# Will this change to a Trainium2 kernel pass its check?

The kernel runs 3 model parts in a row (gptneo, yuan, nllbd) on the 8 cores of one Trainium2 chip. It is written with Tile and Bass and kept as a source tree under src/, which a build step joins into one file. The check builds it, runs it in the instruction-level simulator with the race detector on, and compares the outputs with a reference. The source before the change passes.

## The change

~~~diff
--- a/src/common/exchange.py
+++ b/src/common/exchange.py
@@ -3,8 +3,10 @@
 LANDING = ["g_got", "y0", "y_mix", "y1", "n_got", "n_mixes", "n_parts", "y2"]
 def opened(core, slots):
     return core.tc.collective(replica_groups=[list(range(8))], sems=len(slots), shared_outs=[core.mem[n] for n in LANDING])
-def gather(core, out, own, arrived, sent, pattern):
-    core.cc.remote_dma_broadcast_einops(out, own, remote_sem=core.slot[arrived], local_sem=core.slot[sent], repeat=pattern)
-def scatter(core, out, parts, arrived, sent, pattern, sizes):
-    core.cc.remote_dma_broadcast_einops(out, parts, remote_sem=core.slot[arrived], local_sem=core.slot[sent], rearrange=pattern, sizes=sizes)
+def gather(core, out, own, arrived, sent):
+    slot = core.slot
+    core.cc.remote_dma_broadcast_einops(out, own, remote_sem=slot[arrived], local_sem=slot[sent], repeat="R p f -> S p R f")
+def scatter(core, out, parts, arrived, sent):
+    slot = core.slot
+    core.cc.remote_dma_broadcast_einops(out, parts, remote_sem=slot[arrived], local_sem=slot[sent], rearrange="R p S f -> S p R f")
 
--- /dev/null
+++ b/src/common/products.py
@@ -0,0 +1,10 @@
+def chain(core, acc, pairs, start=True, stop=True):
+    n = len(pairs)
+    for i, (a, b) in enumerate(pairs):
+        x = core.nc.tensor.matmul(acc, a, b, start=start and i == 0, stop=stop and i == n - 1)
+    return x
+def row(core, acc, bias, stop=False):
+    return core.nc.tensor.matmul(acc, core.mem["ones"][0:1, :], bias, start=True, stop=stop)
+def add(core, acc, terms, start=False, stop=False):
+    return chain(core, acc, [(core.mem["ident"], t) for t in terms], start, stop)
+
--- /dev/null
+++ b/src/common/softmax.py
@@ -0,0 +1,10 @@
+from src.common.types import ACT, ALU
+def exponentials(core, out, scores, shift, scale, total):
+    return core.nc.scalar.activation(out, scores, ACT.Exp, bias=shift, scale=scale, accum_out=total)
+def shares(core, parts, total, inverse, sem, at):
+    dve, s = core.nc.vector, core.sem[sem]
+    dve.reciprocal(inverse, total).then_inc(s, 1)
+    dve.wait_ge(s, at + 1)
+    for out, values in parts:
+        dve.tensor_scalar(out, values, inverse, None, ALU.mult).then_inc(s, 1)
+
--- /dev/null
+++ b/src/gptneo/config.py
@@ -0,0 +1,6 @@
+WIDTH = 2048
+HIDDEN = 8192 // 8
+EPS = 1e-5
+BLOCKS = WIDTH // 128
+UNITS = HIDDEN // 128
+
--- a/src/gptneo/norm.py
+++ b/src/gptneo/norm.py
@@ -2,12 +2,13 @@
 from src.common.norm import row_stats
 from src.common.types import ALU
 from src.common.vectors import ROWS, first
+from src.gptneo.config import EPS, WIDTH
 def run(core):
     nc, mem, sem = core.nc, core.mem, core.sem
     pe, act, dve = nc.tensor, nc.scalar, nc.vector
     small, xn = mem["small"], mem["g_xn"]
     dve.wait_ge(sem["g_in"], 16)
-    row_stats(core, mem["g_x"], 2048, 1e-5, small[:, 0:24], small[:, 24:26], small[:, 26:28], "g_norm", 0)
+    row_stats(core, mem["g_x"], WIDTH, EPS, small[:, 0:24], small[:, 24:26], small[:, 26:28], "g_norm", 0)
     dve.wait_ge(sem["g_norm"], 4)
     dve.tensor_scalar(xn, mem["g_x"], small[:, 24:25], small[:, 27:28], ALU.subtract, ALU.mult).then_inc(sem["g_xn"], 1)
     vectors.turn(core)
--- a/src/gptneo/reduce.py
+++ b/src/gptneo/reduce.py
@@ -1,24 +1,22 @@
+from src.common import products
+from src.common.exchange import ARRIVED, gather, scatter
 from src.common.vectors import WIDTHS, first
-from src.common.exchange import ARRIVED, gather, scatter
 def send_parts(core):
     sem, pool = core.sem, core.nc.gpsimd
     pool.wait_ge(sem["g_pa"], 2)
     pool.wait_ge(sem["g_pv"], 2)
-    scatter(core, core.mem["g_got"], core.mem["g_part"], "g_parts", "sent", "R p S f -> S p R f", None)
+    scatter(core, core.mem["g_got"], core.mem["g_part"], "g_parts", "sent")
 def run(core):
     nc, mem, sem = core.nc, core.mem, core.sem
     pe, dve, pool = nc.tensor, nc.vector, nc.gpsimd
-    acc, y0_own, y0 = mem["g_y0"], mem["y0_own"], mem["y0"]
+    acc, at = mem["g_y0"], first(WIDTHS, "gptneo_b_down")
     pe.wait_ge(sem["g_own"], 1)
-    at = first(WIDTHS, "gptneo_b_down")
-    pe.matmul(acc, mem["ident"], mem["x_own"], start=True, stop=False)
-    pe.matmul(acc, mem["ones"][0:1, :], mem["brow"][0:1, at : at + 256], start=False, stop=False)
+    products.row(core, acc, mem["brow"][0:1, at : at + 256])
+    products.add(core, acc, [mem["x_own"]])
     pe.wait_ge(sem["g_parts"], ARRIVED)
-    for r in range(8):
-        i = pe.matmul(acc, mem["ident"], mem["g_got"][:, r], start=False, stop=r == 7)
-    i.then_inc(sem["g_y0p"], 1)
+    products.add(core, acc, [mem["g_got"][:, r] for r in range(8)], stop=True).then_inc(sem["g_y0p"], 1)
     dve.wait_ge(sem["g_y0p"], 1)
-    dve.tensor_copy(y0_own, acc).then_inc(sem["g_y0"], 1)
+    dve.tensor_copy(mem["y0_own"], acc).then_inc(sem["g_y0"], 1)
     pool.wait_ge(sem["g_y0"], 1)
-    gather(core, y0, y0_own, "g_y0_all", "sent", "R p f -> S p R f")
+    gather(core, mem["y0"], mem["y0_own"], "g_y0_all", "sent")
 
--- a/src/nllbd/attend.py
+++ b/src/nllbd/attend.py
@@ -1,22 +1,7 @@
-from src.common.types import ACT, ALU, FREE
 from src.common.exchange import gather
-BLOCKS = (1, 3)
-FLIPPED = (2, 1)
-def queries(core, i):
-    nc, mem, sem = core.nc, core.mem, core.sem
-    pe, act, dve = nc.tensor, nc.scalar, nc.vector
-    if i == 0:
-        pe.wait_ge(sem["mask"], 2)
-        for h in range(2):
-            pe.matmul(mem[f"n_sc{h}"][:, :128], mem["ident"], mem["mask"], start=True, stop=False)
-    pe.wait_ge(sem["n_post"], (2, 6)[i])
-    for b, bank in ((0, "n_qp"), (1, "n_kp"))[: FLIPPED[i]]:
-        pe.transpose(mem[bank], mem["n_out"][:, 128 * b : 128 * b + 128], mem["ident"]).then_inc(sem["n_flip"], 1)
-    act.wait_ge(sem["n_flip"], 2 * i + 1)
-    act.activation(mem["n_qT"], mem["n_qp"], ACT.Copy, scale=0.125).then_inc(sem["n_flipe"], 1)
-    if i == 0:
-        dve.wait_ge(sem["n_flip"], 2)
-        dve.tensor_copy(mem["n_kT"], mem["n_kp"]).then_inc(sem["n_flipe"], 1)
+from src.common.softmax import exponentials, shares
+from src.common.types import FREE
+from src.nllbd.config import BLOCKS
 def run(core, i):
     nc, mem, sem = core.nc, core.mem, core.sem
     pe, act, dve, pool = nc.tensor, nc.scalar, nc.vector, nc.gpsimd
@@ -33,12 +18,11 @@
         dve.reduce_max(small[:, 32 + h : 33 + h], mem[f"n_sc{h}"][:, :n], FREE, negate=True).then_inc(sem["n_max"], 1)
     for h in range(2):
         act.wait_ge(sem["n_max"], 2 * i + h + 1)
-        act.activation(mem["n_p"][:, h, :n], mem[f"n_sc{h}"][:, :n], ACT.Exp, bias=small[:, 32 + h : 33 + h], accum_out=small[:, 34 + h : 35 + h]).then_inc(sem["n_exp"], 1)
+        exponentials(core, mem["n_p"][:, h, :n], mem[f"n_sc{h}"][:, :n], small[:, 32 + h : 33 + h], 1.0, small[:, 34 + h : 35 + h]).then_inc(sem["n_exp"], 1)
     for h in range(2):
         dve.wait_ge(sem["n_exp"], 2 * i + h + 1)
-        dve.reciprocal(small[:, 36 + h : 37 + h], small[:, 34 + h : 35 + h]).then_inc(sem["n_prob"], 1)
-        dve.wait_ge(sem["n_prob"], 4 * i + 2 * h + 1)
-        dve.tensor_scalar(mem["n_pb"][:, h, :n], mem["n_p"][:, h, :n], small[:, 36 + h : 37 + h], None, ALU.mult).then_inc(sem["n_prob"], 1)
+        part = (mem["n_pb"][:, h, :n], mem["n_p"][:, h, :n])
+        shares(core, [part], small[:, 34 + h : 35 + h], small[:, 36 + h : 37 + h], "n_prob", 4 * i + 2 * h)
         pe.wait_ge(sem["n_prob"], 4 * i + 2 * h + 2)
         for c in range(BLOCKS[i]):
             x = pe.transpose(mem[f"n_pt{h}"][:, c, :], mem["n_pb"][:, h, 128 * c : 128 * c + 128], mem["ident"])
@@ -59,5 +43,5 @@
         act.wait_ge(sem["sent"], 96)
     act.copy(mem["n_mix_own"], mem["n_mx"]).then_inc(sem["n_mixe"], 1)
     pool.wait_ge(sem["n_mixe"], i + 1)
-    gather(core, mem["n_mixes"], mem["n_mix_own"], ("n_mix_a", "n_mix_c")[i], "sent", "R p f -> S p R f")
+    gather(core, mem["n_mixes"], mem["n_mix_own"], ("n_mix_a", "n_mix_c")[i], "sent")
 
--- /dev/null
+++ b/src/nllbd/config.py
@@ -0,0 +1,12 @@
+EPS = 1e-5
+SCALE = 0.125
+SITES = ("a", "c", "m")
+WIDTH = {"a": 384, "c": 128, "m": 512}
+COL = {"a": 0, "c": 384, "m": 512}
+BIAS = {"a": "nllbd_b_q", "c": "nllbd_b_cq", "m": "nllbd_b_up"}
+PIECES = (((0, 256), (256, 384)), ((0, 128),), ((0, 256), (256, 512)))
+POSTS = (0, 4, 6, 10)
+US = (0, 2, 3)
+BLOCKS = (1, 3)
+BEFORE = (3, 5, 8)
+
--- a/src/nllbd/ffn.py
+++ b/src/nllbd/ffn.py
@@ -1,7 +1,6 @@
-from src.common.exchange import ARRIVED, gather, scatter
+from src.common.exchange import scatter
 from src.common.stream import RING, RING_NAMES
 from src.common.types import ACT, ALU
-from src.common.vectors import WIDTHS, first
 from src.nllbd.plan import W_DOWN
 def run(core):
     nc, mem, sem = core.nc, core.mem, core.sem
@@ -30,24 +29,5 @@
     dve.tensor_copy(part[:, 512:1024], mem["n_dn1"]).then_inc(sem["n_dnv"], 1)
     pool.wait_ge(sem["n_dna"], 1)
     pool.wait_ge(sem["n_dnv"], 1)
-    scatter(core, mem["n_parts"], mem["n_part"], "n_parts", "sent", "R p S f -> S p R f", None)
-def reduce(core):
-    nc, mem, sem = core.nc, core.mem, core.sem
-    pe, dve, pool = nc.tensor, nc.vector, nc.gpsimd
-    acc, at = mem["n_y"], first(WIDTHS, "nllbd_b_down")
-    pe.wait_ge(sem["n_xc"], 4)
-    pe.matmul(acc, mem["ones"][0:1, :], mem["brow"][0:1, at : at + 128], start=True, stop=False)
-    pe.matmul(acc, mem["ident"], mem["n_x_bf"], start=False, stop=False)
-    pe.wait_ge(sem["n_x"], 2)
-    pe.matmul(acc, mem["ident"], mem["n_x_lo"], start=False, stop=False)
-    pe.wait_ge(sem["n_parts"], ARRIVED)
-    for r in range(8):
-        x = pe.matmul(acc, mem["ident"], mem["n_parts"][:, r, :], start=False, stop=r == 7)
-    x.then_inc(sem["n_y2"], 1)
-    dve.wait_ge(sem["n_y2"], 1)
-    dve.tensor_copy(mem["n_y2_own"], acc).then_inc(sem["n_y2e"], 1)
-    pool.wait_ge(sem["n_y2e"], 1)
-    gather(core, mem["y2"], mem["n_y2_own"], "n_y2_all", "sent", "R p f -> S p R f")
-    dve.wait_ge(sem["n_y2_all"], ARRIVED)
-    pool.wait_ge(sem["sent"], 176)
+    scatter(core, mem["n_parts"], mem["n_part"], "n_parts", "sent")
 
--- a/src/nllbd/norm.py
+++ b/src/nllbd/norm.py
@@ -1,7 +1,7 @@
+from src.common import products
 from src.common.exchange import ARRIVED, gather
 from src.common.types import ACT, ALU, F32
-from src.nllbd.plan import COL, SITES, WIDTH
-BEFORE = (3, 5, 7)
+from src.nllbd.config import BEFORE, COL, EPS, PIECES, POSTS, SITES, US, WIDTH
 def send(core, i, x, x_bf):
     nc, mem, sem = core.nc, core.mem, core.sem
     pe, act, dve, pool = nc.tensor, nc.scalar, nc.vector, nc.gpsimd
@@ -17,10 +17,7 @@
     dve.bn_stats(pay.bitcast(F32)[:, 64:70], x).then_inc(sem["n_pay"], 1)
     pool.wait_ge(sem["n_paye"], i + 1)
     pool.wait_ge(sem["n_pay"], i + 1)
-    gather(core, mem["n_got"].bitcast(F32), pay.bitcast(F32), f"n_pay_{SITES[i]}", "sent", "R p f -> S p R f")
-PIECES = (((0, 256), (256, 384)), ((0, 128),), ((0, 256), (256, 512)))
-POSTS = (0, 4, 6, 10)
-US = (0, 2, 3)
+    gather(core, mem["n_got"].bitcast(F32), pay.bitcast(F32), f"n_pay_{SITES[i]}", "sent")
 def project(core, i):
     nc, mem, sem = core.nc, core.mem, core.sem
     pe, dve, pool = nc.tensor, nc.vector, nc.gpsimd
@@ -30,16 +27,14 @@
     dve.wait_ge(sem[f"n_pay_{site}"], ARRIVED)
     dve.bn_aggr(small[:, 16:18], got.bitcast(F32)[:, :, 64:70]).then_inc(sem["n_stat"], 1)
     dve.wait_ge(sem["n_stat"], 3 * i + 1)
-    dve.tensor_scalar(small[:, 18:19], small[:, 17:18], 1e-5, None, ALU.add).then_inc(sem["n_stat"], 1)
+    dve.tensor_scalar(small[:, 18:19], small[:, 17:18], EPS, None, ALU.add).then_inc(sem["n_stat"], 1)
     pool.wait_ge(sem["n_stat"], 3 * i + 2)
     pool.tensor_tensor(small[:, 19:20], small[:, 18:19], mem["half"], ALU.pow).then_inc(sem["n_stat"], 1)
     pe.wait_ge(sem[f"n_pay_{site}"], ARRIVED)
     dve.wait_ge(sem["n_rowe"], 2 * i + 2)
     for j, (a, b) in enumerate(PIECES[i]):
         at = POSTS[i] + 2 * j
-        for r in range(8):
-            x = pe.matmul(u[j][:, : b - a], got[:, r, 0:128], w[:, r, a:b], start=r == 0, stop=r == 7)
-        x.then_inc(sem["n_u"], 1)
+        products.chain(core, u[j][:, : b - a], [(got[:, r, 0:128], w[:, r, a:b]) for r in range(8)]).then_inc(sem["n_u"], 1)
         dve.wait_ge(sem["n_u"], US[i] + j + 1)
         dve.scalar_tensor_tensor(z[:, a:b], rows[:, 0, a:b], small[:, 16:17], u[j][:, : b - a], ALU.mult, ALU.subtract, reverse1=True).then_inc(sem["n_post"], 1)
         dve.wait_ge(sem["n_post"], at + 1)
--- a/src/nllbd/plan.py
+++ b/src/nllbd/plan.py
@@ -1,16 +1,13 @@
 from src.common.exchange import ARRIVED
+from src.nllbd.config import SITES
 from src.yuan.plan import NEXT, SOURCES
 SEMS = ["n_rows", "n_rowe", "n_mem", "n_meme", "n_pay", "n_payt", "n_paye", "n_payc", "n_stat", "n_u", "n_post"]
 SEMS += ["n_flip", "n_flipe", "n_sc", "n_max", "n_exp", "n_prob", "n_pt", "n_pte", "n_ptv", "n_mix", "n_mixe", "n_x", "n_xc", "n_xs"]
 SEMS += ["n_ht", "n_hida", "n_hidv", "n_dn", "n_dna", "n_dnv", "n_y2", "n_y2e"]
-SITES = ("a", "c", "m")
 SLOTS = [f"n_pay_{s}" for s in SITES] + ["n_mix_a", "n_mix_c", "n_parts", "n_y2_all"]
 MEM, W_CK, W_CV = (SOURCES + i for i in range(3))
 W_QKV, W_CQ = NEXT, NEXT + 4
 W_O, W_UP, W_CO, W_DOWN = (NEXT + i for i in (5, 6, 7, 8))
-WIDTH = {"a": 384, "c": 128, "m": 512}
-COL = {"a": 0, "c": 384, "m": 512}
-BIAS = {"a": "nllbd_b_q", "c": "nllbd_b_cq", "m": "nllbd_b_up"}
 def rows(core, n):
     return core.ins["nllbd_w_" + n][:, :].rearrange("(r p) n -> p r n", p=128)
 def sources(core):
--- a/src/nllbd/prepare.py
+++ b/src/nllbd/prepare.py
@@ -1,6 +1,7 @@
 from src.common.stream import RING, RING_NAMES
 from src.common.vectors import ROWS, WIDTHS, first
-from src.nllbd.plan import BIAS, COL, SITES, W_CQ, W_QKV, W_UP, WIDTH
+from src.nllbd.config import BIAS, COL, SITES, WIDTH
+from src.nllbd.plan import W_CQ, W_QKV, W_UP
 VECTORS = [(f"nllbd_g_{s}", f"nllbd_b_{s}") for s in SITES]
 def row(core, i, j):
     pe, act, mem, sem = core.nc.tensor, core.nc.scalar, core.mem, core.sem
--- /dev/null
+++ b/src/nllbd/queries.py
@@ -0,0 +1,19 @@
+from src.common.types import ACT
+from src.nllbd.config import SCALE
+FLIPPED = (2, 1)
+def run(core, i):
+    nc, mem, sem = core.nc, core.mem, core.sem
+    pe, act, dve = nc.tensor, nc.scalar, nc.vector
+    if i == 0:
+        pe.wait_ge(sem["mask"], 2)
+        for h in range(2):
+            pe.matmul(mem[f"n_sc{h}"][:, :128], mem["ident"], mem["mask"], start=True, stop=False)
+    pe.wait_ge(sem["n_post"], (2, 6)[i])
+    for b, bank in ((0, "n_qp"), (1, "n_kp"))[: FLIPPED[i]]:
+        pe.transpose(mem[bank], mem["n_out"][:, 128 * b : 128 * b + 128], mem["ident"]).then_inc(sem["n_flip"], 1)
+    act.wait_ge(sem["n_flip"], 2 * i + 1)
+    act.activation(mem["n_qT"], mem["n_qp"], ACT.Copy, scale=SCALE).then_inc(sem["n_flipe"], 1)
+    if i == 0:
+        dve.wait_ge(sem["n_flip"], 2)
+        dve.tensor_copy(mem["n_kT"], mem["n_kp"]).then_inc(sem["n_flipe"], 1)
+
--- /dev/null
+++ b/src/nllbd/reduce.py
@@ -0,0 +1,21 @@
+from src.common import products
+from src.common.exchange import ARRIVED, gather
+from src.common.vectors import WIDTHS, first
+def run(core):
+    nc, mem, sem = core.nc, core.mem, core.sem
+    pe, dve, pool = nc.tensor, nc.vector, nc.gpsimd
+    acc, at = mem["n_y"], first(WIDTHS, "nllbd_b_down")
+    pe.wait_ge(sem["n_xc"], 4)
+    products.row(core, acc, mem["brow"][0:1, at : at + 128])
+    products.add(core, acc, [mem["n_x_bf"]])
+    pe.wait_ge(sem["n_x"], 2)
+    products.add(core, acc, [mem["n_x_lo"]])
+    pe.wait_ge(sem["n_parts"], ARRIVED)
+    products.add(core, acc, [mem["n_parts"][:, r, :] for r in range(8)], stop=True).then_inc(sem["n_y2"], 1)
+    dve.wait_ge(sem["n_y2"], 1)
+    dve.tensor_copy(mem["n_y2_own"], acc).then_inc(sem["n_y2e"], 1)
+    pool.wait_ge(sem["n_y2e"], 1)
+    gather(core, mem["y2"], mem["n_y2_own"], "n_y2_all", "sent")
+    dve.wait_ge(sem["n_y2_all"], ARRIVED)
+    pool.wait_ge(sem["sent"], 176)
+
--- a/src/nllbd/residual.py
+++ b/src/nllbd/residual.py
@@ -1,3 +1,4 @@
+from src.common import products
 from src.common.exchange import ARRIVED
 from src.common.stream import RING, RING_NAMES
 from src.common.types import ALU
@@ -6,21 +7,15 @@
 def add(core, i):
     nc, mem, sem = core.nc, core.mem, core.sem
     pe, act, dve = nc.tensor, nc.scalar, nc.vector
-    acc, at = mem["n_y"], first(WIDTHS, ("nllbd_b_o", "nllbd_b_co")[i])
+    acc, load, at = mem["n_y"], (W_O, W_CO)[i], first(WIDTHS, ("nllbd_b_o", "nllbd_b_co")[i])
     pe.wait_ge(sem["n_xc"], 2 * i)
-    pe.matmul(acc, mem["ones"][0:1, :], mem["brow"][0:1, at : at + 128], start=True, stop=False)
-    if i == 0:
-        pe.matmul(acc, mem["ident"], mem["y1_own"][:, 0:128], start=False, stop=False)
-    else:
-        pe.wait_ge(sem["n_x"], 1)
-        pe.matmul(acc, mem["ident"], mem["n_x_bf"], start=False, stop=False)
-        pe.matmul(acc, mem["ident"], mem["n_x_lo"], start=False, stop=False)
-    load = (W_O, W_CO)[i]
+    products.row(core, acc, mem["brow"][0:1, at : at + 128])
+    pe.wait_ge(sem["n_x"], i)
+    products.add(core, acc, [mem["y1_own"][:, 0:128]] if i == 0 else [mem["n_x_bf"], mem["n_x_lo"]])
     pe.wait_ge(sem[RING_NAMES[load % RING]], 16 * (load // RING + 1))
     pe.wait_ge(sem[("n_mix_a", "n_mix_c")[i]], ARRIVED)
-    for r in range(8):
-        x = pe.matmul(acc, mem["n_mixes"][:, r, :], mem[("n_w_o", "n_w_co")[i]][:, r, :], start=False, stop=r == 7)
-    x.then_inc(sem["n_xs"], 1)
+    w = mem[("n_w_o", "n_w_co")[i]]
+    products.chain(core, acc, [(mem["n_mixes"][:, r, :], w[:, r, :]) for r in range(8)], start=False).then_inc(sem["n_xs"], 1)
     act.wait_ge(sem["n_xs"], i + 1)
     act.copy(mem["n_x_bf"], acc).then_inc(sem["n_xc"], 1)
     dve.wait_ge(sem["n_xc"], 2 * i + 1)
--- a/src/schedule.py
+++ b/src/schedule.py
@@ -1,9 +1,10 @@
 from src.common import consts, exchange, stream, vectors, warm
 from src.gptneo import down, norm, reduce, up
 from src.gptneo import plan as gptneo
-from src.nllbd import attend, ffn, prepare, residual, sources
+from src.nllbd import attend, ffn, prepare, queries, residual, sources
 from src.nllbd import norm as norms
 from src.nllbd import plan as nllbd
+from src.nllbd import reduce as total
 from src.yuan import keys, output, project, rotary, scores, softmax, values
 from src.yuan import plan as yuan
 SEMS = consts.NAMES + stream.RING_NAMES + vectors.NAMES + gptneo.SEMS + yuan.SEMS + nllbd.SEMS
@@ -60,7 +61,7 @@
     stream.issue(core, core.nc.scalar, nllbd.late(core, "a"), nllbd.W_O)
     prepare.row(core, 0, 1)
     norms.project(core, 0)
-    attend.queries(core, 0)
+    queries.run(core, 0)
     attend.run(core, 0)
     prepare.row(core, 1, 0)
     prepare.row(core, 1, 1)
@@ -71,7 +72,7 @@
     stream.issue(core, core.nc.scalar, nllbd.late(core, "c"), nllbd.W_CO)
     sources.values(core)
     norms.project(core, 1)
-    attend.queries(core, 1)
+    queries.run(core, 1)
     attend.run(core, 1)
     prepare.row(core, 2, 0)
     warm.run(core, 1, "warm", w)
@@ -84,5 +85,5 @@
     norms.project(core, 2)
     ffn.run(core)
     warm.run(core, 9, "n_rowp", w)
-    ffn.reduce(core)
+    total.run(core)
 
--- /dev/null
+++ b/src/yuan/config.py
@@ -0,0 +1,6 @@
+WIDTH = 2048
+BLOCKS = WIDTH // 128
+EPS = 1e-6
+SCALE = 0.088388348
+SETS, GROUPS, PAIRS = 2, 32, 4
+
--- a/src/yuan/output.py
+++ b/src/yuan/output.py
@@ -1,4 +1,5 @@
 import concourse.bass as bass
+from src.common import products
 from src.common.exchange import ARRIVED, gather
 from src.common.stream import RING, RING_NAMES
 from src.yuan.plan import W_O
@@ -17,14 +18,12 @@
     pe.wait_ge(sem["y_soft"], 16)
     pe.wait_ge(sem["n_ptv"], c)
     pe.wait_ge(sem["y_res"], 1)
-    pe.matmul(acc, mem["ident"], mem["y0_res"][:, c, :], start=True, stop=False)
+    products.add(core, acc, [mem["y0_res"][:, c, :]], start=True)
     pe.wait_ge(sem["y_mixes"], ARRIVED)
-    for k in range(16):
-        i = pe.matmul(acc, mix[:, k // 2, k % 2, :], w[:, k, :], start=False, stop=k == 15)
-    i.then_inc(sem["y_out"], 1)
+    products.chain(core, acc, [(mix[:, k // 2, k % 2, :], w[:, k, :]) for k in range(16)], start=False).then_inc(sem["y_out"], 1)
     dve.wait_ge(sem["y_out"], c + 1)
     dve.tensor_copy(mem["y1_own"][:, 128 * c : 128 * c + 128], acc).then_inc(sem["y_y1"], 1)
 def spread(core):
     core.nc.gpsimd.wait_ge(core.sem["y_y1"], 2)
-    gather(core, core.mem["y1"], core.mem["y1_own"], "y_y1_all", "sent", "R p f -> S p R f")
+    gather(core, core.mem["y1"], core.mem["y1_own"], "y_y1_all", "sent")
 
--- a/src/yuan/project.py
+++ b/src/yuan/project.py
@@ -1,8 +1,9 @@
-from src.common import flip
+from src.common import flip, products
 from src.common.exchange import ARRIVED
 from src.common.stream import RING, RING_NAMES
 from src.common.types import ACT, ALU
 from src.common.vectors import ROWS, first
+from src.yuan.config import BLOCKS, EPS, WIDTH
 from src.yuan.plan import W_QKV
 def run(core):
     nc, mem, sem = core.nc, core.mem, core.sem
@@ -13,7 +14,7 @@
     act.wait_ge(sem["g_y0_all"], ARRIVED)
     act.activation(mem["y_sq"], y0, ACT.Square, accum_out=small[:, 0:1]).then_inc(sem["y_norm"], 1)
     dve.wait_ge(sem["y_norm"], 1)
-    dve.tensor_scalar(small[:, 1:2], small[:, 0:1], 1.0 / 2048, 1e-6, ALU.mult, ALU.add).then_inc(sem["y_norm"], 1)
+    dve.tensor_scalar(small[:, 1:2], small[:, 0:1], 1.0 / WIDTH, EPS, ALU.mult, ALU.add).then_inc(sem["y_norm"], 1)
     pool.wait_ge(sem["y_norm"], 2)
     pool.tensor_tensor(small[:, 2:3], small[:, 1:2], mem["half"], ALU.pow).then_inc(sem["y_norm"], 1)
     for i in (W_QKV, W_QKV + 1):
@@ -22,12 +23,8 @@
     pe.wait_ge(sem["y_hTa"], 2)
     pe.wait_ge(sem["y_hTv"], 2)
     qk, v = mem["y_qk"].rearrange("p a b c -> p (a b c)"), mem["y_v"]
-    for k in range(16):
-        i = pe.matmul(qk, y0T[:, k, :], w[:, k, 0:2, :].rearrange("p a n -> p (a n)"), start=k == 0, stop=k == 15)
-    i.then_inc(sem["y_proj"], 1)
+    products.chain(core, qk, [(y0T[:, k, :], w[:, k, 0:2, :].rearrange("p a n -> p (a n)")) for k in range(BLOCKS)]).then_inc(sem["y_proj"], 1)
     i = W_QKV + 2
     pe.wait_ge(sem[RING_NAMES[i % RING]], 16 * (i // RING + 1))
-    for k in range(16):
-        i = pe.matmul(v, y0T[:, k, :], w[:, k, 2, :], start=k == 0, stop=k == 15)
-    i.then_inc(sem["y_proj"], 1)
+    products.chain(core, v, [(y0T[:, k, :], w[:, k, 2, :]) for k in range(BLOCKS)]).then_inc(sem["y_proj"], 1)
 
--- a/src/yuan/softmax.py
+++ b/src/yuan/softmax.py
@@ -1,5 +1,6 @@
-from src.common.types import ACT, ALU, FREE
-SCALE = 0.088388348
+from src.common.softmax import exponentials, shares
+from src.common.types import ALU, FREE
+from src.yuan.config import SCALE
 def run(core, s):
     nc, mem, sem = core.nc, core.mem, core.sem
     act, dve = nc.scalar, nc.vector
@@ -17,12 +18,9 @@
     dve.wait_ge(soft, at + 2)
     dve.tensor_scalar(small[:, 5:6], small[:, 4:5], -SCALE, None, ALU.mult).then_inc(soft, 1)
     act.wait_ge(soft, at + 3)
-    act.activation(p[:, 0:129], row[:, 0:129], ACT.Exp, bias=small[:, 5:6], scale=SCALE, accum_out=small[:, 6:7]).then_inc(sem["y_exp"], 1)
+    exponentials(core, p[:, 0:129], row[:, 0:129], small[:, 5:6], SCALE, small[:, 6:7]).then_inc(sem["y_exp"], 1)
     dve.wait_ge(sem["y_exp"], s + 1)
-    dve.reciprocal(small[:, 7:8], small[:, 6:7]).then_inc(soft, 1)
-    dve.wait_ge(soft, at + 4)
-    dve.tensor_scalar(pb, p[:, 0:128], small[:, 7:8], None, ALU.mult).then_inc(soft, 1)
-    dve.tensor_scalar(small[:, 8:9], p[:, 128:129], small[:, 7:8], None, ALU.mult).then_inc(soft, 1)
+    shares(core, [(pb, p[:, 0:128]), (small[:, 8:9], p[:, 128:129])], small[:, 6:7], small[:, 7:8], "y_soft", at + 3)
     dve.wait_ge(soft, at + 5)
     dve.transpose(pt.rearrange("p j g -> p (j g)"), pb).then_inc(soft, 1)
     dve.wait_ge(soft, at + 7)
--- a/src/yuan/values.py
+++ b/src/yuan/values.py
@@ -26,5 +26,5 @@
 def send(core):
     core.nc.gpsimd.wait_ge(core.sem["y_mix"], 2)
     own = core.mem["y_mix_own"].rearrange("p h b -> p (h b)")
-    gather(core, core.mem["y_mix"].rearrange("p r h b -> p r (h b)"), own, "y_mixes", "sent", "R p f -> S p R f")
+    gather(core, core.mem["y_mix"].rearrange("p r h b -> p r (h b)"), own, "y_mixes", "sent")
 
~~~

## Review

The change moves BEFORE in src/nllbd/norm.py from (3, 5, 7) to (3, 5, 8), reorders the bias and residual products, and adds a wait on n_x in the residual. Which waits does BEFORE feed in src/nllbd/norm.py?

~~~text
$ cat -n src/nllbd/norm.py | sed -n '1,60p'
1	from src.common.exchange import ARRIVED, gather
2	from src.common.types import ACT, ALU, F32
3	from src.nllbd.plan import COL, SITES, WIDTH
4	BEFORE = (3, 5, 7)
5	def send(core, i, x, x_bf):
6	    nc, mem, sem = core.nc, core.mem, core.sem
7	    pe, act, dve, pool = nc.tensor, nc.scalar, nc.vector, nc.gpsimd
8	    pay = mem["n_pay"]
9	    for eng in (pe, dve):
10	        eng.wait_ge(*((sem["y_y1"], 1) if i == 0 else (sem["n_xc"], 2 * i - (eng is pe))))
11	    for eng in (act, dve):
12	        eng.wait_ge(sem["sent"], 16 * BEFORE[i])
13	    pe.transpose(mem["n_payp"], x_bf, mem["ident"]).then_inc(sem["n_payt"], 1)
14	    act.wait_ge(sem["gown"], 1)
15	    act.wait_ge(sem["n_payt"], i + 1)
16	    act.activation(pay[:, 0:128], mem["n_payp"], ACT.Copy, scale=mem["gown"][:, i : i + 1]).then_inc(sem["n_paye"], 1)
17	    dve.bn_stats(pay.bitcast(F32)[:, 64:70], x).then_inc(sem["n_pay"], 1)
18	    pool.wait_ge(sem["n_paye"], i + 1)
19	    pool.wait_ge(sem["n_pay"], i + 1)
20	    gather(core, mem["n_got"].bitcast(F32), pay.bitcast(F32), f"n_pay_{SITES[i]}", "sent", "R p f -> S p R f")
21	PIECES = (((0, 256), (256, 384)), ((0, 128),), ((0, 256), (256, 512)))
22	POSTS = (0, 4, 6, 10)
23	US = (0, 2, 3)
24	def project(core, i):
25	    nc, mem, sem = core.nc, core.mem, core.sem
26	    pe, dve, pool = nc.tensor, nc.vector, nc.gpsimd
27	    site = SITES[i]
28	    got, small, u, z = mem["n_got"], mem["small"], (mem["n_u0"], mem["n_u1"]), mem["n_z"]
29	    w, rows = mem[("n_w_qkv", "n_w_cq", "n_w_up")[i]], mem["n_rows"][:, :, COL[site] : COL[site] + WIDTH[site]]
30	    dve.wait_ge(sem[f"n_pay_{site}"], ARRIVED)
31	    dve.bn_aggr(small[:, 16:18], got.bitcast(F32)[:, :, 64:70]).then_inc(sem["n_stat"], 1)
32	    dve.wait_ge(sem["n_stat"], 3 * i + 1)
33	    dve.tensor_scalar(small[:, 18:19], small[:, 17:18], 1e-5, None, ALU.add).then_inc(sem["n_stat"], 1)
34	    pool.wait_ge(sem["n_stat"], 3 * i + 2)
35	    pool.tensor_tensor(small[:, 19:20], small[:, 18:19], mem["half"], ALU.pow).then_inc(sem["n_stat"], 1)
36	    pe.wait_ge(sem[f"n_pay_{site}"], ARRIVED)
37	    dve.wait_ge(sem["n_rowe"], 2 * i + 2)
38	    for j, (a, b) in enumerate(PIECES[i]):
39	        at = POSTS[i] + 2 * j
40	        for r in range(8):
41	            x = pe.matmul(u[j][:, : b - a], got[:, r, 0:128], w[:, r, a:b], start=r == 0, stop=r == 7)
42	        x.then_inc(sem["n_u"], 1)
43	        dve.wait_ge(sem["n_u"], US[i] + j + 1)
44	        dve.scalar_tensor_tensor(z[:, a:b], rows[:, 0, a:b], small[:, 16:17], u[j][:, : b - a], ALU.mult, ALU.subtract, reverse1=True).then_inc(sem["n_post"], 1)
45	        dve.wait_ge(sem["n_post"], at + 1)
46	        dve.wait_ge(sem["n_stat"], 3 * i + 3)
47	        dve.scalar_tensor_tensor(mem["n_out"][:, a:b], z[:, a:b], small[:, 19:20], rows[:, 1, a:b], ALU.mult, ALU.add).then_inc(sem["n_post"], 1)
~~~

BEFORE feeds the waits of the scalar and vector engines on sent at lines 11-12 of src/nllbd/norm.py, 16 times the entry. Hazards to settle: the raised wait may block, the start flags may change values, and the n_x wait may block. What order do the sends and the residual products have in src/schedule.py, which decides the counts on sent and n_x?

~~~text
$ cat -n src/schedule.py | sed -n '1,80p'
1	from src.common import consts, exchange, stream, vectors, warm
2	from src.gptneo import down, norm, reduce, up
3	from src.gptneo import plan as gptneo
4	from src.nllbd import attend, ffn, prepare, residual, sources
5	from src.nllbd import norm as norms
6	from src.nllbd import plan as nllbd
7	from src.yuan import keys, output, project, rotary, scores, softmax, values
8	from src.yuan import plan as yuan
9	SEMS = consts.NAMES + stream.RING_NAMES + vectors.NAMES + gptneo.SEMS + yuan.SEMS + nllbd.SEMS
10	SLOTS = exchange.SLOTS + gptneo.SLOTS + yuan.SLOTS + nllbd.SLOTS
11	def run(core):
12	    gptneo.load_input(core)
13	    vectors.load(core)
14	    mem, sync = core.mem, core.nc.sync
15	    stream.issue(core, sync, gptneo.stream(core), gptneo.UP)
16	    stream.issue(core, sync, yuan.stream(core, sync.partition_id(), nllbd.sources(core), nllbd.projections(core)), gptneo.END)
17	    consts.build(core)
18	    pid = core.nc.gpsimd.partition_id()
19	    norm.run(core)
20	    gptneo.own_input(core, pid)
21	    vectors.own_gains(core, pid)
22	    consts.build_late(core)
23	    up.run(core)
24	    vectors.spread_turns(core)
25	    down.run(core)
26	    reduce.send_parts(core)
27	    keys.transpose(core, range(0, 8))
28	    reduce.run(core)
29	    output.residual(core, pid)
30	    keys.transpose(core, range(8, 16))
31	    warm.run(core, 16, "y_sc0", mem["y_k0"][:, 0, :])
32	    project.run(core)
33	    rotary.turn(core)
34	    rotary.flip(core)
35	    for n in range(16, 32):
36	        scores.cached(core, 0, [2 * n - 32, 2 * n - 31])
37	        keys.transpose(core, [n])
38	    scores.new(core)
39	    rotary.expand(core, 1)
40	    softmax.run(core, 0)
41	    scores.cached(core, 1, range(16))
42	    softmax.new_value(core, 0)
43	    sources.flip(core)
44	    scores.cached(core, 1, range(16, 32))
45	    sources.keys(core)
46	    values.run(core, 0, range(2))
47	    softmax.run(core, 1)
48	    values.close(core, 0)
49	    softmax.new_value(core, 1)
50	    values.run(core, 1, range(3))
51	    values.close(core, 1)
52	    values.send(core)
53	    prepare.row(core, 0, 0)
54	    warm.run(core, 3, "warm", core.mem["y_v1"][:, 0, :])
55	    output.run(core, 0)
56	    norms.send(core, 0, core.mem["y1_own"][:, 0:128], core.mem["y1_own"][:, 0:128])
57	def decode(core):
58	    mem = core.mem
59	    w = mem["n_w_qkv"].rearrange("p r n -> p (r n)")[:, 0:512]
60	    stream.issue(core, core.nc.scalar, nllbd.late(core, "a"), nllbd.W_O)
61	    prepare.row(core, 0, 1)
62	    norms.project(core, 0)
63	    attend.queries(core, 0)
64	    attend.run(core, 0)
65	    prepare.row(core, 1, 0)
66	    prepare.row(core, 1, 1)
67	    output.run(core, 1)
68	    residual.add(core, 0)
69	    norms.send(core, 1, mem["n_x"], mem["n_x_bf"])
70	    residual.keep(core, 0)
71	    stream.issue(core, core.nc.scalar, nllbd.late(core, "c"), nllbd.W_CO)
72	    sources.values(core)
73	    norms.project(core, 1)
74	    attend.queries(core, 1)
75	    attend.run(core, 1)
76	    prepare.row(core, 2, 0)
77	    warm.run(core, 1, "warm", w)
78	    residual.add(core, 1)
79	    norms.send(core, 2, mem["n_x"], mem["n_x_bf"])
80	    output.spread(core)
~~~

Lines 79-80 of src/schedule.py place norms.send for site 2 ahead of output.spread. The raised wait may need a later send. Which lines of src issue a remote transfer or call gather or scatter at all, so that the list of senders on sent is complete?

~~~text
$ grep -rnE 'remote_dma|gather\(|scatter\(|core\.cc|collective|ARRIVED =|slot\b|SLOTS' src
src/main.py:19:    with exchange.opened(core, schedule.SLOTS) as cc:
src/main.py:20:        core.open(cc, schedule.SLOTS)
src/main.py:26:        cc.wait_inc(core.slot["y_y1_all"], exchange.ARRIVED, acquire=[mem["y1"]])
src/gptneo/reduce.py:7:    scatter(core, core.mem["g_got"], core.mem["g_part"], "g_parts", "sent", "R p S f -> S p R f", None)
src/gptneo/reduce.py:23:    gather(core, y0, y0_own, "g_y0_all", "sent", "R p f -> S p R f")
src/gptneo/plan.py:3:SLOTS = ["g_parts", "g_y0_all"]
src/nllbd/norm.py:20:    gather(core, mem["n_got"].bitcast(F32), pay.bitcast(F32), f"n_pay_{SITES[i]}", "sent", "R p f -> S p R f")
src/nllbd/plan.py:7:SLOTS = [f"n_pay_{s}" for s in SITES] + ["n_mix_a", "n_mix_c", "n_parts", "n_y2_all"]
src/nllbd/ffn.py:33:    scatter(core, mem["n_parts"], mem["n_part"], "n_parts", "sent", "R p S f -> S p R f", None)
src/nllbd/ffn.py:50:    gather(core, mem["y2"], mem["n_y2_own"], "n_y2_all", "sent", "R p f -> S p R f")
src/nllbd/attend.py:62:    gather(core, mem["n_mixes"], mem["n_mix_own"], ("n_mix_a", "n_mix_c")[i], "sent", "R p f -> S p R f")
src/schedule.py:10:SLOTS = exchange.SLOTS + gptneo.SLOTS + yuan.SLOTS + nllbd.SLOTS
src/common/core.py:8:        self.cc, self.slot = cc, dict(zip(slots, cc.sems))
src/common/core.py:9:        self.sem |= {n: c.sem for n, c in self.slot.items()}
src/common/exchange.py:1:SLOTS = ["sent"]
src/common/exchange.py:2:ARRIVED = 16
src/common/exchange.py:5:    return core.tc.collective(replica_groups=[list(range(8))], sems=len(slots), shared_outs=[core.mem[n] for n in LANDING])
src/common/exchange.py:6:def gather(core, out, own, arrived, sent, pattern):
src/common/exchange.py:7:    core.cc.remote_dma_broadcast_einops(out, own, remote_sem=core.slot[arrived], local_sem=core.slot[sent], repeat=pattern)
src/common/exchange.py:8:def scatter(core, out, parts, arrived, sent, pattern, sizes):
src/common/exchange.py:9:    core.cc.remote_dma_broadcast_einops(out, parts, remote_sem=core.slot[arrived], local_sem=core.slot[sent], rearrange=pattern, sizes=sizes)
src/yuan/output.py:29:    gather(core, core.mem["y1"], core.mem["y1_own"], "y_y1_all", "sent", "R p f -> S p R f")
src/yuan/values.py:29:    gather(core, core.mem["y_mix"].rearrange("p r h b -> p r (h b)"), own, "y_mixes", "sent", "R p f -> S p R f")
src/yuan/plan.py:5:SLOTS = ["y_mixes", "y_y1_all"]
~~~

The grep shows the calls to gather or scatter; output.spread at line 80 of src/schedule.py follows the third norms.send, and ahead of that send only seven run. Which waits on sent and on the mix copy stand in src/nllbd/attend.py before its gather?

~~~text
$ cat -n src/nllbd/attend.py | sed -n '1,63p'
1	from src.common.types import ACT, ALU, FREE
2	from src.common.exchange import gather
3	BLOCKS = (1, 3)
4	FLIPPED = (2, 1)
5	def queries(core, i):
6	    nc, mem, sem = core.nc, core.mem, core.sem
7	    pe, act, dve = nc.tensor, nc.scalar, nc.vector
8	    if i == 0:
9	        pe.wait_ge(sem["mask"], 2)
10	        for h in range(2):
11	            pe.matmul(mem[f"n_sc{h}"][:, :128], mem["ident"], mem["mask"], start=True, stop=False)
12	    pe.wait_ge(sem["n_post"], (2, 6)[i])
13	    for b, bank in ((0, "n_qp"), (1, "n_kp"))[: FLIPPED[i]]:
14	        pe.transpose(mem[bank], mem["n_out"][:, 128 * b : 128 * b + 128], mem["ident"]).then_inc(sem["n_flip"], 1)
15	    act.wait_ge(sem["n_flip"], 2 * i + 1)
16	    act.activation(mem["n_qT"], mem["n_qp"], ACT.Copy, scale=0.125).then_inc(sem["n_flipe"], 1)
17	    if i == 0:
18	        dve.wait_ge(sem["n_flip"], 2)
19	        dve.tensor_copy(mem["n_kT"], mem["n_kp"]).then_inc(sem["n_flipe"], 1)
20	def run(core, i):
21	    nc, mem, sem = core.nc, core.mem, core.sem
22	    pe, act, dve, pool = nc.tensor, nc.scalar, nc.vector, nc.gpsimd
23	    n, kT, small = 128 * BLOCKS[i], mem[("n_kT", "n_ckT")[i]], mem["small"]
24	    value = (lambda c: mem["n_out"][:, 256:384]) if i == 0 else (lambda c: mem["n_cv"][:, c, :])
25	    pe.wait_ge(sem["n_flipe"], (2, 3)[i])
26	    if i == 1:
27	        pe.wait_ge(sem["n_meme"], 5)
28	    for h in range(2):
29	        hs = slice(64 * h, 64 * h + 64)
30	        pe.matmul(mem[f"n_sc{h}"][:, :n], mem["n_qT"][hs, :], kT[hs, :], start=i == 1, stop=True).then_inc(sem["n_sc"], 1)
31	    for h in range(2):
32	        dve.wait_ge(sem["n_sc"], 2 * i + h + 1)
33	        dve.reduce_max(small[:, 32 + h : 33 + h], mem[f"n_sc{h}"][:, :n], FREE, negate=True).then_inc(sem["n_max"], 1)
34	    for h in range(2):
35	        act.wait_ge(sem["n_max"], 2 * i + h + 1)
36	        act.activation(mem["n_p"][:, h, :n], mem[f"n_sc{h}"][:, :n], ACT.Exp, bias=small[:, 32 + h : 33 + h], accum_out=small[:, 34 + h : 35 + h]).then_inc(sem["n_exp"], 1)
37	    for h in range(2):
38	        dve.wait_ge(sem["n_exp"], 2 * i + h + 1)
39	        dve.reciprocal(small[:, 36 + h : 37 + h], small[:, 34 + h : 35 + h]).then_inc(sem["n_prob"], 1)
40	        dve.wait_ge(sem["n_prob"], 4 * i + 2 * h + 1)
41	        dve.tensor_scalar(mem["n_pb"][:, h, :n], mem["n_p"][:, h, :n], small[:, 36 + h : 37 + h], None, ALU.mult).then_inc(sem["n_prob"], 1)
42	        pe.wait_ge(sem["n_prob"], 4 * i + 2 * h + 2)
43	        for c in range(BLOCKS[i]):
44	            x = pe.transpose(mem[f"n_pt{h}"][:, c, :], mem["n_pb"][:, h, 128 * c : 128 * c + 128], mem["ident"])
45	        x.then_inc(sem["n_pt"], 1)
46	    act.wait_ge(sem["n_pt"], 2 * i + 1)
47	    act.copy(mem["n_pT"][:, 0, : BLOCKS[i], :], mem["n_pt0"][:, : BLOCKS[i], :]).then_inc(sem["n_pte"], 1)
48	    dve.wait_ge(sem["n_pt"], 2 * i + 2)
49	    dve.tensor_copy(mem["n_pT"][:, 1, : BLOCKS[i], :], mem["n_pt1"][:, : BLOCKS[i], :]).then_inc(sem["n_ptv"], 1)
50	    pe.wait_ge(sem["n_post"], (4, 6)[i])
51	    for h in range(2):
52	        hs = slice(64 * h, 64 * h + 64)
53	        pe.wait_ge(sem[("n_pte", "n_ptv")[h]], i + 1)
54	        for c in range(BLOCKS[i]):
55	            x = pe.matmul(mem["n_mx"][hs, :], value(c)[:, hs], mem["n_pT"][:, h, c, :], start=c == 0, stop=c == BLOCKS[i] - 1)
56	    x.then_inc(sem["n_mix"], 1)
57	    act.wait_ge(sem["n_mix"], i + 1)
58	    if i == 1:
59	        act.wait_ge(sem["sent"], 96)
60	    act.copy(mem["n_mix_own"], mem["n_mx"]).then_inc(sem["n_mixe"], 1)
61	    pool.wait_ge(sem["n_mixe"], i + 1)
62	    gather(core, mem["n_mixes"], mem["n_mix_own"], ("n_mix_a", "n_mix_c")[i], "sent", "R p f -> S p R f")
~~~

Which semaphores does src/nllbd/residual.py wait on and increment, including n_x, and is anything sent there?

~~~text
$ cat -n src/nllbd/residual.py | sed -n '1,50p'
1	from src.common.exchange import ARRIVED
2	from src.common.stream import RING, RING_NAMES
3	from src.common.types import ALU
4	from src.common.vectors import WIDTHS, first
5	from src.nllbd.plan import W_CO, W_O
6	def add(core, i):
7	    nc, mem, sem = core.nc, core.mem, core.sem
8	    pe, act, dve = nc.tensor, nc.scalar, nc.vector
9	    acc, at = mem["n_y"], first(WIDTHS, ("nllbd_b_o", "nllbd_b_co")[i])
10	    pe.wait_ge(sem["n_xc"], 2 * i)
11	    pe.matmul(acc, mem["ones"][0:1, :], mem["brow"][0:1, at : at + 128], start=True, stop=False)
12	    if i == 0:
13	        pe.matmul(acc, mem["ident"], mem["y1_own"][:, 0:128], start=False, stop=False)
14	    else:
15	        pe.wait_ge(sem["n_x"], 1)
16	        pe.matmul(acc, mem["ident"], mem["n_x_bf"], start=False, stop=False)
17	        pe.matmul(acc, mem["ident"], mem["n_x_lo"], start=False, stop=False)
18	    load = (W_O, W_CO)[i]
19	    pe.wait_ge(sem[RING_NAMES[load % RING]], 16 * (load // RING + 1))
20	    pe.wait_ge(sem[("n_mix_a", "n_mix_c")[i]], ARRIVED)
21	    for r in range(8):
22	        x = pe.matmul(acc, mem["n_mixes"][:, r, :], mem[("n_w_o", "n_w_co")[i]][:, r, :], start=False, stop=r == 7)
23	    x.then_inc(sem["n_xs"], 1)
24	    act.wait_ge(sem["n_xs"], i + 1)
25	    act.copy(mem["n_x_bf"], acc).then_inc(sem["n_xc"], 1)
26	    dve.wait_ge(sem["n_xc"], 2 * i + 1)
27	    dve.tensor_copy(mem["n_x"], acc).then_inc(sem["n_xc"], 1)
28	def keep(core, i):
29	    dve, mem, sem = core.nc.vector, core.mem, core.sem
30	    dve.wait_ge(sem["n_xc"], 2 * i + 2)
31	    dve.tensor_tensor(mem["n_x_lo"], mem["n_x"], mem["n_x_bf"], ALU.subtract).then_inc(sem["n_x"], 1)
~~~

What stands in src/yuan/output.py ahead of the gather in spread, and who waits there?

~~~text
$ cat -n src/yuan/output.py | sed -n '1,30p'
1	import concourse.bass as bass
2	from src.common.exchange import ARRIVED, gather
3	from src.common.stream import RING, RING_NAMES
4	from src.yuan.plan import W_O
5	def residual(core, pid):
6	    pool, mem, sem = core.nc.gpsimd, core.mem, core.sem
7	    pool.wait_ge(sem["g_y0_all"], ARRIVED)
8	    y0 = mem["y0"].rearrange("p r f -> p (r f)")
9	    for c in range(2):
10	        i = pool.tensor_copy(mem["y0_res"][:, c, :], y0[:, bass.ds(pid * 128 + 1024 * c, 128)])
11	    i.then_inc(sem["y_res"], 1)
12	def run(core, c):
13	    pe, dve, mem, sem = core.nc.tensor, core.nc.vector, core.mem, core.sem
14	    acc, mix, w = mem[f"y_y1{c}"], mem["y_mix"], mem[f"y_w_o{c}"]
15	    i = W_O[c]
16	    pe.wait_ge(sem[RING_NAMES[i % RING]], 16 * (i // RING + 1))
17	    pe.wait_ge(sem["y_soft"], 16)
18	    pe.wait_ge(sem["n_ptv"], c)
19	    pe.wait_ge(sem["y_res"], 1)
20	    pe.matmul(acc, mem["ident"], mem["y0_res"][:, c, :], start=True, stop=False)
21	    pe.wait_ge(sem["y_mixes"], ARRIVED)
22	    for k in range(16):
23	        i = pe.matmul(acc, mix[:, k // 2, k % 2, :], w[:, k, :], start=False, stop=k == 15)
24	    i.then_inc(sem["y_out"], 1)
25	    dve.wait_ge(sem["y_out"], c + 1)
26	    dve.tensor_copy(mem["y1_own"][:, 128 * c : 128 * c + 128], acc).then_inc(sem["y_y1"], 1)
27	def spread(core):
28	    core.nc.gpsimd.wait_ge(core.sem["y_y1"], 2)
29	    gather(core, core.mem["y1"], core.mem["y1_own"], "y_y1_all", "sent", "R p f -> S p R f")
~~~

Sends take the sent slot through src/common/exchange.py. What is the order of run and decode in src/main.py?

~~~text
$ cat -n src/main.py | sed -n '1,40p'
1	from concourse.mybir import EngineType
2	from src import schedule
3	from src.common import exchange
4	from src.common.core import Core
5	ALL = ("core_a", "core_b", "hbm")
6	def input_shard_spec():
7	    cols, rows, vec = (None, ALL), (ALL, None), (ALL,)
8	    spec = {"gptneo_w_up": cols, "gptneo_b_up": vec, "gptneo_b_down": vec, "gptneo_w_down": rows}
9	    spec |= {f"yuan_w_{n}": cols for n in "qkv"}
10	    spec |= {f"yuan_{n}_past": (None, ALL, None, None) for n in "kv"}
11	    for n in ("q", "k", "v", "o", "cq", "ck", "cv", "co", "up", "down"):
12	        spec[f"nllbd_w_{n}"] = rows if n == "down" else cols
13	        spec[f"nllbd_b_{n}"] = vec
14	    return spec
15	def tile_stack_gptneo_yuan_nllbd_kernel(tc, ins, outs):
16	    nc = tc.nc
17	    core = Core(tc, ins, schedule.SEMS)
18	    mem = core.mem
19	    with exchange.opened(core, schedule.SLOTS) as cc:
20	        core.open(cc, schedule.SLOTS)
21	        with tc.tile_critical(name="layers"):
22	            schedule.run(core)
23	        with tc.tile_critical(name="decode", sync_engine=EngineType.Pool):
24	            schedule.decode(core)
25	        tc.no_sync_barrier()
26	        cc.wait_inc(core.slot["y_y1_all"], exchange.ARRIVED, acquire=[mem["y1"]])
27	    nc.sync.dma_start(outs[0][:, :], mem["y0"].rearrange("p r f -> p (r f)"))
28	    for c in range(2):
29	        half = outs[1][:, 1024 * c : 1024 * c + 1024].rearrange("p (r f) -> p r f", r=8)
30	        nc.sync.dma_start(half, mem["y1"][:, :, 128 * c : 128 * c + 128])
31	    nc.scalar.dma_start(outs[2][:, :], mem["y2"].rearrange("p r f -> p (r f)"))
~~~

src/main.py puts run and decode in tile_critical blocks in sequence. The sent semaphore is also reachable through core.sem, as line 9 of src/common/core.py suggests. Which lines in src increment n_paye, n_xc or n_x, the semaphores around the raised wait and the new n_x wait?

~~~text
$ grep -rnE '"n_paye"|"n_xc"|"n_x"\]|"y_y1"|"brow|"n_payt"' src
src/gptneo/reduce.py:15:    pe.matmul(acc, mem["ones"][0:1, :], mem["brow"][0:1, at : at + 256], start=False, stop=False)
src/gptneo/up.py:9:    pe.wait_ge(sem["brow"], 16 * len(WIDTHS))
src/gptneo/up.py:12:        pe.matmul(mem[f"g_up{m // 4}"][:, m % 4, :], mem["brow"][0:1, at + 128 * m : at + 128 * m + 128], mem["ones"][0:1, :], start=m % 4 == 0, stop=False, skip_group_check=True)
src/nllbd/norm.py:10:        eng.wait_ge(*((sem["y_y1"], 1) if i == 0 else (sem["n_xc"], 2 * i - (eng is pe))))
src/nllbd/norm.py:13:    pe.transpose(mem["n_payp"], x_bf, mem["ident"]).then_inc(sem["n_payt"], 1)
src/nllbd/norm.py:15:    act.wait_ge(sem["n_payt"], i + 1)
src/nllbd/norm.py:16:    act.activation(pay[:, 0:128], mem["n_payp"], ACT.Copy, scale=mem["gown"][:, i : i + 1]).then_inc(sem["n_paye"], 1)
src/nllbd/norm.py:18:    pool.wait_ge(sem["n_paye"], i + 1)
src/nllbd/sources.py:23:    pe.matmul(mem["n_memk"], mem["brow"][0:1, at : at + 128], mem["ones"][0:1, 0:1].to_broadcast([1, 384]), start=False, stop=True).then_inc(sem["n_mem"], 1)
src/nllbd/sources.py:35:        x = pe.matmul(mem["n_memv"][:, c, :], mem["ones"][0:1, :], mem["brow"][0:1, at : at + 128], start=False, stop=True, skip_group_check=True)
src/nllbd/plan.py:3:SEMS = ["n_rows", "n_rowe", "n_mem", "n_meme", "n_pay", "n_payt", "n_paye", "n_payc", "n_stat", "n_u", "n_post"]
src/nllbd/plan.py:4:SEMS += ["n_flip", "n_flipe", "n_sc", "n_max", "n_exp", "n_prob", "n_pt", "n_pte", "n_ptv", "n_mix", "n_mixe", "n_x", "n_xc", "n_xs"]
src/nllbd/ffn.py:38:    pe.wait_ge(sem["n_xc"], 4)
src/nllbd/ffn.py:39:    pe.matmul(acc, mem["ones"][0:1, :], mem["brow"][0:1, at : at + 128], start=True, stop=False)
src/nllbd/ffn.py:41:    pe.wait_ge(sem["n_x"], 2)
src/nllbd/prepare.py:20:        x = pe.matmul(ps, mem["ones"][0:1, :], mem["brow"][0:1, b : b + WIDTH[site]], start=False, stop=True)
src/nllbd/residual.py:10:    pe.wait_ge(sem["n_xc"], 2 * i)
src/nllbd/residual.py:11:    pe.matmul(acc, mem["ones"][0:1, :], mem["brow"][0:1, at : at + 128], start=True, stop=False)
src/nllbd/residual.py:15:        pe.wait_ge(sem["n_x"], 1)
src/nllbd/residual.py:25:    act.copy(mem["n_x_bf"], acc).then_inc(sem["n_xc"], 1)
src/nllbd/residual.py:26:    dve.wait_ge(sem["n_xc"], 2 * i + 1)
src/nllbd/residual.py:27:    dve.tensor_copy(mem["n_x"], acc).then_inc(sem["n_xc"], 1)
src/nllbd/residual.py:30:    dve.wait_ge(sem["n_xc"], 2 * i + 2)
src/nllbd/residual.py:31:    dve.tensor_tensor(mem["n_x_lo"], mem["n_x"], mem["n_x_bf"], ALU.subtract).then_inc(sem["n_x"], 1)
src/schedule.py:69:    norms.send(core, 1, mem["n_x"], mem["n_x_bf"])
src/schedule.py:79:    norms.send(core, 2, mem["n_x"], mem["n_x_bf"])
src/common/arena.py:76:    "brow": (R8 + 30 * KB, (3072,), BF),
src/common/vectors.py:2:NAMES = ["vrow", "brow", "vec", "gown"]
src/common/vectors.py:18:        act.dma_start(mem["brow"][0:1, at : at + width], src).then_inc(sem["brow"], 16)
src/common/vectors.py:30:    pe.wait_ge(sem["brow"], 16 * len(WIDTHS))
src/common/vectors.py:32:    pe.matmul(mem["cs_p"], mem["ones"][0:1, :], mem["brow"][0:1, at : at + 128], start=True, stop=True).then_inc(sem["vec"], 1)
src/yuan/output.py:26:    dve.tensor_copy(mem["y1_own"][:, 128 * c : 128 * c + 128], acc).then_inc(sem["y_y1"], 1)
src/yuan/output.py:28:    core.nc.gpsimd.wait_ge(core.sem["y_y1"], 2)
src/yuan/plan.py:4:SEMS += ["y_qx", "y_soft", "y_exp", "y_dg", "y_pv", "y_pn", "y_mx", "y_mix", "y_out", "y_y1", "y_res"]
~~~

What stands in src/nllbd/ffn.py on the scalar, vector and pool engines before its scatter and its gather?

~~~text
$ cat -n src/nllbd/ffn.py | sed -n '1,52p'
1	from src.common.exchange import ARRIVED, gather, scatter
2	from src.common.stream import RING, RING_NAMES
3	from src.common.types import ACT, ALU
4	from src.common.vectors import WIDTHS, first
5	from src.nllbd.plan import W_DOWN
6	def run(core):
7	    nc, mem, sem = core.nc, core.mem, core.sem
8	    pe, act, dve, pool = nc.tensor, nc.scalar, nc.vector, nc.gpsimd
9	    for c in range(2):
10	        pe.wait_ge(sem["n_post"], 8 + 2 * c)
11	        for m in range(2):
12	            block = mem["n_out"][:, 256 * c + 128 * m : 256 * c + 128 * m + 128]
13	            x = pe.transpose(mem[f"n_htp{c}"][:, m, :], block, mem["ident"])
14	        x.then_inc(sem["n_ht"], 1)
15	    act.wait_ge(sem["n_ht"], 1)
16	    act.activation(mem["n_hidT"][:, 0:2, :], mem["n_htp0"], ACT.Relu).then_inc(sem["n_hida"], 1)
17	    dve.wait_ge(sem["n_ht"], 2)
18	    dve.tensor_scalar(mem["n_hidT"][:, 2:4, :], mem["n_htp1"], 0.0, None, ALU.max).then_inc(sem["n_hidv"], 1)
19	    pe.wait_ge(sem[RING_NAMES[W_DOWN % RING]], 16 * (W_DOWN // RING + 1))
20	    for m in range(4):
21	        pe.wait_ge(sem["n_hida" if m < 2 else "n_hidv"], 1)
22	        for n in range(2):
23	            x = pe.matmul(mem[f"n_dn{n}"], mem["n_hidT"][:, m, :], mem["n_w_down"][:, m, 512 * n : 512 * n + 512], start=m == 0, stop=m == 3)
24	            if m == 3:
25	                x.then_inc(sem["n_dn"], 1)
26	    part = mem["n_part"].rearrange("p s f -> p (s f)")
27	    act.wait_ge(sem["n_dn"], 1)
28	    act.copy(part[:, 0:512], mem["n_dn0"]).then_inc(sem["n_dna"], 1)
29	    dve.wait_ge(sem["n_dn"], 2)
30	    dve.tensor_copy(part[:, 512:1024], mem["n_dn1"]).then_inc(sem["n_dnv"], 1)
31	    pool.wait_ge(sem["n_dna"], 1)
32	    pool.wait_ge(sem["n_dnv"], 1)
33	    scatter(core, mem["n_parts"], mem["n_part"], "n_parts", "sent", "R p S f -> S p R f", None)
34	def reduce(core):
35	    nc, mem, sem = core.nc, core.mem, core.sem
36	    pe, dve, pool = nc.tensor, nc.vector, nc.gpsimd
37	    acc, at = mem["n_y"], first(WIDTHS, "nllbd_b_down")
38	    pe.wait_ge(sem["n_xc"], 4)
39	    pe.matmul(acc, mem["ones"][0:1, :], mem["brow"][0:1, at : at + 128], start=True, stop=False)
40	    pe.matmul(acc, mem["ident"], mem["n_x_bf"], start=False, stop=False)
41	    pe.wait_ge(sem["n_x"], 2)
42	    pe.matmul(acc, mem["ident"], mem["n_x_lo"], start=False, stop=False)
43	    pe.wait_ge(sem["n_parts"], ARRIVED)
44	    for r in range(8):
45	        x = pe.matmul(acc, mem["ident"], mem["n_parts"][:, r, :], start=False, stop=r == 7)
46	    x.then_inc(sem["n_y2"], 1)
47	    dve.wait_ge(sem["n_y2"], 1)
48	    dve.tensor_copy(mem["n_y2_own"], acc).then_inc(sem["n_y2e"], 1)
49	    pool.wait_ge(sem["n_y2e"], 1)
50	    gather(core, mem["y2"], mem["n_y2_own"], "n_y2_all", "sent", "R p f -> S p R f")
51	    dve.wait_ge(sem["n_y2_all"], ARRIVED)
52	    pool.wait_ge(sem["sent"], 176)
~~~

Eleven sends and the passing final wait of 176 at src/nllbd/ffn.py line 52 give 176 / 11 = 16. With seven sends ahead of norms.send for site 2, the count is 7 x 16 = 112, below 128. Does the check stop on this wait?

## Verdict

1. The change regroups code, shares product helpers, and raises BEFORE[2] from 7 to 8. The scalar and vector waits at line 12 of src/nllbd/norm.py become sent >= 128 instead of 112.
2. By src/schedule.py, sends before norms.send(2) are g_parts, g_y0_all, y_mixes, n_pay_a, n_mix_a, n_pay_c, n_mix_c: seven. The eighth is n_pay_m itself; output.spread (line 80), the scatter and the y2 gather follow.
3. The increment of 16 is inferred from 11 sends and the final wait of 176; no line printed the number.
4. The pool issues n_pay_m after n_paye 3 and n_pay 3 (lines 18-19), whose activation and bn_stats stand behind the raised waits. The y1 gather stands behind that on the pool. The count stays at 112: a cycle. The old wait of 112 could be met, and sufficed for reuse of n_pay.
5. The n_x wait gets i: 0 in the first product, 1 in the second after keep(0), as before; this cannot block.
6. In gptneo the bias row starts the bank and x_own adds after g_own; brow was awaited by the tensor engine in src/gptneo/up.py line 9. Start and stop flags elsewhere match.
7. shares waits at + 1, the old counts. The default activation scale is likely 1.0, unread. This does not outweigh step 4.

Forecast: deadlock.

## The check

~~~text
tile_stack_gptneo_yuan_nllbd.py: 40 modules, 1114 lines
E   concourse.bass_interp.DeadlockException: Deadlock detected!
Core 3 deadlocked waiting for Sem193 (collective_4_88), sem=0 is_ge 16 in I-2253
Core 3 deadlocked waiting for Sem162 (n_paye), sem=2 is_ge 3 in I-1933
Core 3 deadlocked waiting for Sem189 (collective_0_88), sem=112 is_ge 128 in I-1929
Core 3 deadlocked waiting for Sem189 (collective_0_88), sem=112 is_ge 128 in I-1931
Core 3 deadlocked waiting for Sem196 (collective_7_88), sem=0 is_ge 16 in I-1965
(cores stuck: [0, 1, 2, 3, 4, 5, 6, 7]; every core's waits and its program are in check.log)
1 failed
~~~

## Finding the cause

The check stopped as the review expected: sent stands at 112 while I-1929 and I-1931 wait for 128, and n_paye stands at 2 of 3. That confirms seven sends at 16 each. Does returning the third entry of BEFORE in src/nllbd/config.py to 7 cure it?

The run stops with collective_0_88 at 112 in two waits for 128, and with n_paye at 2 in a wait for 3. collective_0_88 is likely the sent slot, the first in SLOTS. In src/nllbd/norm.py norms.send makes the scalar and vector engines wait for 16 * BEFORE[i] on sent. Seven sends precede the third call: g_parts, g_y0_all, y_mixes, n_pay_a, n_mix_a, n_pay_c and n_mix_c, 7 x 16 = 112. The eighth send is that call's own gather, which the pool issues after n_paye reaches 3, and the scalar engine raises n_paye behind the wait for 128. output.spread comes later on the pool. The change wrote BEFORE = (3, 5, 8) in src/nllbd/config.py, where src/nllbd/norm.py had held 7.

~~~diff
--- a/src/nllbd/config.py
+++ b/src/nllbd/config.py
@@ -8,5 +8,5 @@
 POSTS = (0, 4, 6, 10)
 US = (0, 2, 3)
 BLOCKS = (1, 3)
-BEFORE = (3, 5, 8)
+BEFORE = (3, 5, 7)
 
~~~

The kernel likely passes: the third norms.send waits for 112, which seven sends supply, and the other regrouped products, waits and counts match the old code in the lines that were read.

~~~text
tile_stack_gptneo_yuan_nllbd.py: 40 modules, 1114 lines
Relative error of output 0 in the simulator: 2.730e-03
Relative error of output 1 in the simulator: 3.998e-03
Relative error of output 2 in the simulator: 6.332e-03
1 passed
~~~

## Why

The change set the third entry of BEFORE to 8 in src/nllbd/config.py, where src/nllbd/norm.py had held 7. In the third norms.send the scalar and vector engines therefore waited for 128 on sent. Seven sends come earlier in src/schedule.py and account for 112. The eighth is that call's own gather of n_pay, which the pool issues once n_paye and n_pay reach 3, and the instructions that raise both stand behind the waits for 128. The changed kernel deadlocked with a semaphore at 112 against 128 and n_paye at 2 against 3; restoring 7, the one edit, made the check pass.

In these runs, the third norms.send held when it waited for the 112 of seven earlier sends, and failed when it waited for 128.

Read before the verdict: src/nllbd/norm.py:1-60, src/schedule.py:1-80, src/nllbd/attend.py:1-63, src/nllbd/residual.py:1-50, src/yuan/output.py:1-30, src/main.py:1-40, src/nllbd/ffn.py:1-52.
